# Will this change to a Trainium2 kernel pass its check?

The kernel runs 3 model parts in a row (switch, bloom560, glmedge) on the 8 cores of one Trainium2 chip. It is written with Tile and Bass and kept as a source tree under src/, which a build step joins into one file. The check builds it, runs it in the instruction-level simulator with the race detector on, and compares the outputs with a reference. The source before the change passes.

## The change

~~~diff
--- a/src/schedule.py
+++ b/src/schedule.py
@@ -2,7 +2,7 @@
 from src.common.exchange import blocks_to_rank0, exchange, gather_halves, on_rank0, rows_to_rank0
 from src.glmedge import sections as glm
 from src.switch import sections as switch
-from src.switch.fallback import fallback, read_flag
+from src.switch.fallback import fallback
 HEADS, ROWS = "R p S t -> S p R t", "R (S j) a f -> S (R j) a f"
 def run(k):
     a = k.a
@@ -11,10 +11,9 @@
         exchange(k, [(a.got1[:], a.mix1[:])], rearrange=HEADS)
         switch.dispatch(k)
         exchange(k, [(a.sent_in[:], a.sent[:])], rearrange=ROWS, sizes=dict(j=16))
-        flag = read_flag(k)
+        fallback(k)
         switch.expert(k)
         exchange(k, [(a.back_in[:], a.back[:])], rearrange=ROWS, sizes=dict(j=16))
-        fallback(k, flag)
         bloom.begin(k)
         flat = lambda tile: tile.rearrange("p r k t -> p r (k t)")
         gather_halves(k, [(flat(out[:]), a.z2t[:, c, :, :].rearrange("p k t -> p (k t)")) for c, out in enumerate((a.zall2_0, a.zall2_1))])
--- a/src/switch/fallback.py
+++ b/src/switch/fallback.py
@@ -38,9 +38,8 @@
         for lo, hi in WIDE:
             nc.tensor.matmul(a.ps[:, lo:hi], a.ident[:], a.fterm[:, i, lo:hi], start=False, stop=i == 1, skip_group_check=True)
     nc.vector.memset(a.comb[:], 0.0)
-def read_flag(k):
-    return k.nc.values_load(k.a.flag[0:1, 0:1], min_val=0, max_val=1)
-def fallback(k, flag):
+def fallback(k):
+    flag = k.nc.values_load(k.a.flag[0:1, 0:1], min_val=0, max_val=1)
     with k.tc.If(flag != 0, preferred_fallthrough_block=False):
         tokens(k)
         with k.tc.For_i(0, E, 1) as e:
--- a/src/switch/route.py
+++ b/src/switch/route.py
@@ -35,6 +35,7 @@
     dve.wait(nc.tensor, dve(v.tensor_copy(a.nrowb[:, 0:1], ps[:, 16:17])))
     pe.wait(v, pe(nc.tensor.matmul(ps[:, 17:18], a.blocks[:], a.nrowb[:, 0:1], start=True, stop=True)))
     dve(v.tensor_copy(a.nrow[:, 1:2], ps[:, 17:18]))
+    overflow(k)
 def receiver(k):
     a, v, dve = k.a, k.nc.vector, k.dve
     dve.wait(v, dve.n)
@@ -43,9 +44,7 @@
     dve.wait(v, dve(v.tensor_tensor(a.val[:, 0, :], a.val[:, 0, :], a.val[:, 1, :], op=ALU.mult)))
     dve.wait(v, dve(v.tensor_scalar(a.val[:, 0, :], a.val[:, 0, :], -1.0, None, op0=ALU.add)))
     v.tensor_scalar(a.compact[:, 0, :], a.count[:], a.val[:, 0, 0:1], None, op0=ALU.is_equal)
-    ready = dve(v.tensor_scalar(a.compact[:, 1, :], a.count[:], a.val[:, 0, 1:2], None, op0=ALU.is_equal))
-    overflow(k)
-    return ready
+    return dve(v.tensor_scalar(a.compact[:, 1, :], a.count[:], a.val[:, 0, 1:2], None, op0=ALU.is_equal))
 def overflow(k):
     a, v, dve = k.a, k.nc.vector, k.dve
     one = lambda i: a.ncmax[0:1, i : i + 1]
--- a/src/switch/sections.py
+++ b/src/switch/sections.py
@@ -84,10 +84,11 @@
         k, "switch_dispatch",
         pe="ps ident selg compact xo got1 wo1 sel h1 rhl zeros below mown mexp ones mall blocks nrowb",
         act="ps zeros junk_s rr",
-        dve="ps gown gownf mown rank sel pos16 selg gall mall mine mexp nrow nrowb cnt ncmax flag row16 val compact count comb expand h1 rr rhl",
+        dve="ps gown gownf mown rank sel pos16 selg gall mall mine mexp nrow nrowb cnt ncmax row16 val compact count comb expand h1 rr rhl",
     ):
         route.sender(k)
         route.counts(k)
+        finished(k, k.dve, "flag")
         touch(k, pe="wo1", act="sent", dve="h1", bank=6)
         warm(k, 6, 8)
         outproj.select(k, outproj.project(k))
~~~

## Review

The diff moves fallback(k) ahead of switch.expert, moves overflow from receiver to the end of a route function, and drops flag from one list while adding finished(k, k.dve, "flag"). What do the first 80 lines of src/switch/sections.py show of these names?

~~~text
$ cat -n src/switch/sections.py | sed -n '1,80p'
1	from src.bloom560 import load as bloom_load
2	from src.bloom560 import prepare
3	from src.common import columns, constants
4	from src.common.norm import LN_EXP
5	from src.common.order import finished, section
6	from src.common.warm import touch, warm
7	from src.switch import attention, experts, front, load, outproj, qkv, route
8	def attend(k):
9	    nc, a = k.nc, k.a
10	    with section(
11	        k, "switch_attention",
12	        pe="ps ident zeros x1all h1t r1h r1l w_qkv qa1 qb1 k1 p1 pt1 v1 nat1 flip",
13	        act="ps x1all junk_s r1 rb1 h1t w_qkv w_raw ga1f v1 s1 negm1 p1 pt1",
14	        dve="ps ga1 gm1 ga1f gm1f x1all junk_v r1 rb1 h1t w_qkv w_raw k1 qa1 qb1 row16 same16 count counti bias_a bias_b s1 negm1 pt1 rec1 nat1 mix1",
15	        pool=constants.ALL + " gx2 bx2 wext2 r1 r1h r1l v1 mix1 qa1 qb1",
16	    ):
17	        nc.scalar.preload_act_table_set(LN_EXP)
18	        ident, filled, late = constants.build(k)
19	        ones = k.pool(nc.gpsimd.memset(a.v1[:, :, :, 64:65], 1.0))
20	        for tile in (a.qa1, a.qb1, a.mix1):
21	            zeros = k.pool(nc.gpsimd.memset(tile[:], 0.0))
22	        left_out = prepare.zero(k)
23	        got_x = front.load_x(k, 0)
24	        got_c = columns.direct(k, a.ga1, "switch_g_a", 6)
25	        got_w = qkv.load_w(k, (1, 0))
26	        got_x |= front.load_x(k, 1)
27	        got_w |= qkv.load_w(k, (2,))
28	        k.find_index()
29	        got_b = load.load_bias(k)
30	        load.load_out_projection(k)
31	        load.load_own_tokens(k)
32	        route.load_gates(k)
33	        got_m = columns.direct(k, a.gm1, "switch_g_m", 6)
34	        load.load_expert(k)
35	        bloom_load.load_qkv(k, left_out)
36	        bloom_load.load_vectors(k)
37	        columns.load_turned(k)
38	        bloom_load.load_out_projection(k)
39	        bloom_load.load_up(k, (0,))
40	        k.pool.wait(nc.tensor, ident)
41	        ready, last = {}, {}
42	        for i in range(4):
43	            front.turn(k, got_x, ready, i)
44	            front.square(k, got_x, i, last)
45	        nc.vector.wait_ge(*got_c)
46	        gain = k.dve(nc.vector.tensor_copy(a.ga1f[:], a.ga1[:]))
47	        folded = qkv.fold_gain(k, got_w, gain, (0, 1))
48	        r0, terms = front.rstd(k, 0, last)
49	        k.pool.wait(nc.tensor, filled)
50	        warm(k, 3, 8)
51	        rb = front.rows(k, 0, terms)
52	        for i in (4, 5):
53	            front.square(k, got_x, i, last)
54	        k.pool.wait(nc.vector, zeros)
55	        keys = qkv.project(k, 1, 0, ready, folded)
56	        k.act.wait(nc.tensor, rb)
57	        queries = qkv.project(k, 0, 0, ready, folded)
58	        k.act.wait(nc.vector, rb)
59	        qkv.scale(k, 1, 0, keys)
60	        qkv.scale(k, 0, 0, queries)
61	        for i in range(4, 8):
62	            front.turn(k, got_x, ready, i)
63	        for i in (6, 7):
64	            front.square(k, got_x, i, last)
65	        r1, terms = front.rstd(k, 1, last)
66	        keys = qkv.project(k, 1, 1, ready, folded)
67	        rb = front.rows(k, 1, terms)
68	        folded_v = qkv.fold_gain(k, got_w, gain, (2,))
69	        k.act.wait(nc.tensor, rb)
70	        queries = qkv.project(k, 0, 1, ready, folded)
71	        k.act.wait(nc.vector, rb)
72	        qkv.scale(k, 1, 1, keys)
73	        qkv.scale(k, 0, 1, queries)
74	        queries = qkv.query_b(k)
75	        v0 = qkv.project_v(k, 0, folded_v, r0, ones, ready[6])
76	        v1 = qkv.project_v(k, 1, folded_v, r1, ones, ready[7])
77	        attention.attention(k, [(k.dve, queries), (k.pool, late)], v1, got_b)
78	        nc.vector.wait_ge(*got_m)
79	        k.dve(nc.vector.tensor_copy(a.gm1f[:], a.gm1[:]))
80	        constants.build_rows(k, late)
~~~

Those lines show the attention section only; finished and section come from src.common.order. What do lines 80 on of src/switch/sections.py issue after route.counts, and what does the expert section list?

~~~text
$ cat -n src/switch/sections.py | sed -n '80,150p'
80	        constants.build_rows(k, late)
81	def dispatch(k):
82	    a = k.a
83	    with section(
84	        k, "switch_dispatch",
85	        pe="ps ident selg compact xo got1 wo1 sel h1 rhl zeros below mown mexp ones mall blocks nrowb",
86	        act="ps zeros junk_s rr",
87	        dve="ps gown gownf mown rank sel pos16 selg gall mall mine mexp nrow nrowb cnt ncmax flag row16 val compact count comb expand h1 rr rhl",
88	    ):
89	        route.sender(k)
90	        route.counts(k)
91	        touch(k, pe="wo1", act="sent", dve="h1", bank=6)
92	        warm(k, 6, 8)
93	        outproj.select(k, outproj.project(k))
94	        finished(k, k.act, "sent")
95	        finished(k, k.dve, "sent")
96	        route.turn(k, route.receiver(k))
97	def expert(k):
98	    nc, a = k.nc, k.a
99	    with section(
100	        k, "switch_experts",
101	        pe="ps sent_in compact hc w_e_gate w_e_up hid1 w_e_down expand eo zeros ident vrows wraw2 ba2 wext2 bx2",
102	        act="ps zeros gm1f hc relu1 eo wraw2 ga2f wqkv2",
103	        dve="ps cols bias2 gm1f hc relu1 hid1 eo alibi2 slope2 ga2 gx2 gm2 bm2 ga2f gx2f gm2f bm2f wqkv2 wext2",
104	        pool="hid1 alibi2",
105	    ):
106	        touch(k, pe="compact", act="hc relu1", dve="hid1")
107	        tail = k.pool(nc.gpsimd.memset(a.hid1[:, :, experts.SLOTS :], 0.0))
108	        ready = experts.compaction(k)
109	        warm(k, 5, 3)
110	        k.pe.wait(nc.sync, k.pe.n)
111	        bloom_load.load_up(k, (1, 3, 4, 5, 6))
112	        aside = prepare.alongside(k)
113	        hid = experts.gate_up(k, ready, aside)
114	        for _ in aside:
115	            pass
116	        experts.expand(k, hid, experts.down(k, hid, tail))
117	        finished(k, k.act, "back")
118	        finished(k, k.dve, "back")
119	        prepare.biases(k)
~~~

The attention lines did not show overflow or the sender. Which function does the diff append overflow(k) to in src/switch/route.py, and which tiles and semaphores does overflow read and write?

~~~text
$ cat -n src/switch/route.py | sed -n '1,80p'
1	import concourse.bass as bass
2	from src.common.arena import BF
3	from src.common.kernel import ALU, AX, src
4	from src.switch.config import SLOTS, WINDOW
5	def load_gates(k):
6	    g, st, a = k.ins["switch_gates"], k.stream, k.a
7	    for b in range(4):
8	        st.load(a.gall, a.gall[32 * b : 32 * b + 32, :, :], src(g, 2048 * b, (8, 32), (256, 8), (1, 8)))
9	    st.load(a.gown, a.gown[:], src(g, k.pid_s * 256, (2048, 4), (8, 32), (1, 8)))
10	def sender(k):
11	    nc, a, v, dve, ps = k.nc, k.a, k.nc.vector, k.dve, k.a.bank(7)
12	    v.tensor_copy(a.gownf[:], a.gown[:])
13	    dve.wait(nc.tensor, dve(v.tensor_scalar(a.mown[:], a.gown[:], 0.0, None, op0=ALU.not_equal)))
14	    k.pe.wait(v, k.pe(nc.tensor.matmul(ps[:, 0:8], a.below[:], a.mown[:], start=True, stop=True)))
15	    dve.wait(v, dve(v.scalar_tensor_tensor(a.rank[:], ps[:, 0:8], 1.0, a.mown[:], op0=ALU.add, op1=ALU.mult)))
16	    dve.wait(v, dve(v.tensor_scalar(a.rank[:], a.rank[:], -1.0, None, op0=ALU.add)))
17	    wide = lambda x: x.unsqueeze(2).broadcast_to([128, 8, 16])
18	    for h in range(2):
19	        sel, pos = a.sel[:, h, :].rearrange("p (c j) -> p c j", c=8), a.pos16[:, h, :].unsqueeze(1).broadcast_to([128, 8, 16])
20	        last = v.tensor_tensor(sel, wide(a.rank[:]), pos, op=ALU.is_equal)
21	    dve.wait(v, dve(last))
22	    for h in range(2):
23	        sel, selg = (x[:, h, :].rearrange("p (c j) -> p c j", c=8) for x in (a.sel, a.selg))
24	        last = v.tensor_tensor(selg, sel, wide(a.gown[:]), op=ALU.mult)
25	    return dve(last)
26	def counts(k):
27	    nc, a, v, dve, pe, ps = k.nc, k.a, k.nc.vector, k.dve, k.pe, k.a.bank(7)
28	    dve.wait(v, dve(v.tensor_scalar(a.mall[:], a.gall[:], 0.0, None, op0=ALU.not_equal)))
29	    dve.wait(v, dve(v.tensor_copy(a.mine[:], a.mall[:, :, bass.ds(k.pid, 1)].rearrange("p r c -> p (r c)"))))
30	    dve.wait(nc.tensor, dve(v.tensor_copy(a.mexp[:], a.mine[:].unsqueeze(2).broadcast_to([128, 8, 16]))))
31	    nc.tensor.matmul(ps[:, 16:17], a.mexp[:].rearrange("p d j -> p (d j)"), a.ones[:, 0:1], start=True, stop=True)
32	    pe.wait(v, pe(nc.tensor.matmul(ps[0:1, 64:128], a.ones[:, 0:1], a.mall[:].rearrange("p r c -> p (r c)"), start=True, stop=True)))
33	    v.tensor_copy(a.nrow[:, 0:1], ps[:, 16:17])
34	    v.tensor_copy(a.cnt[0:1, :], ps[0:1, 64:128])
35	    dve.wait(nc.tensor, dve(v.tensor_copy(a.nrowb[:, 0:1], ps[:, 16:17])))
36	    pe.wait(v, pe(nc.tensor.matmul(ps[:, 17:18], a.blocks[:], a.nrowb[:, 0:1], start=True, stop=True)))
37	    dve(v.tensor_copy(a.nrow[:, 1:2], ps[:, 17:18]))
38	def receiver(k):
39	    a, v, dve = k.a, k.nc.vector, k.dve
40	    dve.wait(v, dve.n)
41	    v.tensor_scalar(a.val[:, 0, :], a.row16[:], a.nrow[:, 0:1], None, op0=ALU.is_lt)
42	    dve.wait(v, dve(v.tensor_scalar(a.val[:, 1, :], a.row16[:], a.nrow[:, 1:2], 1.0, op0=ALU.add, op1=ALU.add)))
43	    dve.wait(v, dve(v.tensor_tensor(a.val[:, 0, :], a.val[:, 0, :], a.val[:, 1, :], op=ALU.mult)))
44	    dve.wait(v, dve(v.tensor_scalar(a.val[:, 0, :], a.val[:, 0, :], -1.0, None, op0=ALU.add)))
45	    v.tensor_scalar(a.compact[:, 0, :], a.count[:], a.val[:, 0, 0:1], None, op0=ALU.is_equal)
46	    ready = dve(v.tensor_scalar(a.compact[:, 1, :], a.count[:], a.val[:, 0, 1:2], None, op0=ALU.is_equal))
47	    overflow(k)
48	    return ready
49	def overflow(k):
50	    a, v, dve = k.a, k.nc.vector, k.dve
51	    one = lambda i: a.ncmax[0:1, i : i + 1]
52	    v.tensor_reduce(one(9), a.cnt[0:1, :], axis=AX.X, op=ALU.max)
53	    dve.wait(v, dve(v.tensor_reduce(a.ncmax[0:1, 0:8], a.cnt[0:1, :].rearrange("p (r c) -> p c r", c=8), axis=AX.X, op=ALU.add)))
54	    dve.wait(v, dve(v.tensor_reduce(one(8), a.ncmax[0:1, 0:8], axis=AX.X, op=ALU.max)))
55	    dve.wait(v, dve(v.tensor_scalar(one(8), one(8), float(SLOTS), None, op0=ALU.is_gt)))
56	    dve.wait(v, dve(v.tensor_scalar(one(9), one(9), float(WINDOW), None, op0=ALU.is_gt)))
57	    dve.wait(v, dve(v.tensor_tensor(one(10), one(8), one(9), op=ALU.max)))
58	    dve(v.tensor_copy(a.flag[0:1, 0:1], one(10)))
59	def turn(k, ready):
60	    nc, a, v = k.nc, k.a, k.nc.vector
61	    bank = a.bank(7, dtype=BF)
62	    k.dve.wait(nc.tensor, ready)
63	    for h in range(2):
64	        nc.tensor.transpose(bank[:, 128 * h : 128 * h + 128], a.selg[:, h, :], a.ident[:])
65	        for s in range(2):
66	            last = nc.tensor.transpose(bank[:, 256 + 256 * s + 128 * h : 384 + 256 * s + 128 * h], a.compact[:, h, 128 * s : 128 * s + 128], a.ident[:])
67	    k.pe.wait(v, k.pe(last))
68	    v.tensor_copy(a.comb[:].rearrange("p h t -> p (h t)"), bank[:, 0:256])
69	    k.dve(v.tensor_copy(a.expand[:].rearrange("p s h t -> p (s h t)"), bank[:, 256:768]))
~~~

The attention lines did not show the fallback body. Which tiles and PSUM banks does src/switch/fallback.py read and write inside the If, and on which engines?

~~~text
$ cat -n src/switch/fallback.py | sed -n '1,80p'
1	import concourse.bass as bass
2	from src.common.arena import BF
3	from src.common.kernel import ACTF, ALU, chain
4	from src.switch.config import E, FT, KT
5	from src.switch.outproj import WIDE
6	def tokens(k):
7	    nc, a = k.nc, k.a
8	    nc.vector.tensor_scalar_mul(a.fh[:], a.h1[:], a.rr[:, 0:1])
9	    turned = a.bank(2, dtype=BF)[:, 0:768]
10	    for t in range(KT):
11	        nc.tensor.transpose(turned[:, 128 * t : 128 * t + 128], a.fh[:, t::KT], a.ident[:])
12	    for t in range(KT):
13	        nc.vector.tensor_scalar_mul(a.ft[:, t, :], turned[:, 128 * t : 128 * t + 128], a.gm1f[:, t : t + 1])
14	    nc.vector.memset(a.facc[:], 0.0)
15	def expert(k, e):
16	    nc, a, ins = k.nc, k.a, k.ins
17	    gate, up = (ins[f"switch_w_{name}"][bass.ds(e, 1), :, :].rearrange("e (p k) f -> p (e k) f", p=128) for name in ("gate", "up"))
18	    down = ins["switch_w_down"][bass.ds(e, 1), :, :].rearrange("e (k p) f -> p (e k) f", p=128)
19	    for m in range(FT):
20	        cols, out = slice(128 * m, 128 * m + 128), a.bank(3)
21	        nc.sync.dma_start(out=a.fw[:, 0, :, :], in_=gate[:, :, cols])
22	        nc.sync.dma_start(out=a.fw[:, 1, :, :], in_=up[:, :, cols])
23	        nc.sync.dma_start(out=a.fd[:], in_=down[:, m, :])
24	        for i in range(2):
25	            chain(nc, out[:, 128 * i : 128 * i + 128], ((a.fw[:, i, t, :], a.ft[:, t, :]) for t in range(KT)))
26	        nc.scalar.activation(a.frelu[:], out[:, 0:128], ACTF.Relu)
27	        nc.vector.tensor_tensor(a.fhid[:], a.frelu[:], out[:, 128:256], op=ALU.mult)
28	        for lo, hi in WIDE:
29	            nc.tensor.matmul(a.ps[:, 2048 + lo : 2048 + hi], a.fhid[:], a.fd[:, lo:hi], start=m == 0, stop=m == FT - 1)
30	    nc.vector.tensor_copy(a.fgate[:], a.gownf[:, bass.ds(e, 1)])
31	    for lo, hi in WIDE:
32	        nc.vector.scalar_tensor_tensor(a.facc[:, lo:hi], a.ps[:, 2048 + lo : 2048 + hi], a.fgate[:], a.facc[:, lo:hi], op0=ALU.mult, op1=ALU.add)
33	def add(k):
34	    nc, a = k.nc, k.a
35	    nc.vector.tensor_copy(a.fterm[:, 0, :], a.facc[:])
36	    nc.vector.tensor_tensor(a.fterm[:, 1, :], a.facc[:], a.fterm[:, 0, :], op=ALU.subtract)
37	    for i in range(2):
38	        for lo, hi in WIDE:
39	            nc.tensor.matmul(a.ps[:, lo:hi], a.ident[:], a.fterm[:, i, lo:hi], start=False, stop=i == 1, skip_group_check=True)
40	    nc.vector.memset(a.comb[:], 0.0)
41	def read_flag(k):
42	    return k.nc.values_load(k.a.flag[0:1, 0:1], min_val=0, max_val=1)
43	def fallback(k, flag):
44	    with k.tc.If(flag != 0, preferred_fallthrough_block=False):
45	        tokens(k)
46	        with k.tc.For_i(0, E, 1) as e:
47	            expert(k, e)
48	        add(k)
~~~

The attention lines showed that section and finished are imported from src.common.order. How do section and finished there express ordering to Tile?

~~~text
$ cat -n src/common/order.py | sed -n '1,80p'
1	from contextlib import contextmanager
2	class Counter:
3	    def __init__(self, tc, name, engine):
4	        self.sem, self.engine, self.n = tc.alloc_semaphore(name), engine, 0
5	        self.seen = {}
6	    def __call__(self, ins, by=1):
7	        ins.then_inc(self.sem, by)
8	        self.n += by
9	        return self.n
10	    def wait(self, engine, tick):
11	        if tick > self.seen.get(engine, 0):
12	            engine.wait_ge(self.sem, tick)
13	            self.seen[engine] = tick
14	    def reset(self):
15	        self.n, self.seen = 0, {}
16	def finished(k, counter, *names):
17	    k.early.setdefault((counter.sem, counter.n), []).extend(getattr(k.a, x)[:] for x in names)
18	@contextmanager
19	def section(k, name, **uses):
20	    counters = dict(pe=k.pe, act=k.act, dve=k.dve, pool=k.pool)
21	    for c in counters.values():
22	        c.reset()
23	    k.stream.reset()
24	    k.early, done = {}, {}
25	    with k.tc.tile_critical(name=name, done=done):
26	        yield
27	        for which, names in uses.items():
28	            c = counters[which]
29	            assert c.n, (name, which)
30	            done.setdefault((c.sem, c.n), []).extend(getattr(k.a, x)[:] for x in names.split())
31	        for key, tensors in (*k.early.items(), *k.stream.done.items()):
32	            done.setdefault(key, []).extend(tensors)
~~~

Order.py showed that section hands done to tile_critical, with a list of tiles under each pair of semaphore and count. Overflow runs on DVE ticks with cnt, ncmax and flag; the fallback writes fh, ft, fw, fd, facc, frelu, fhid, fgate, fterm, comb, banks 2 and 3, a.ps from column 2048 and a.ps from column lo. Hazards: overlaid fallback memory, PSUM banks, flag timing. Where are the fallback tiles, flag and comb placed?

~~~text
$ grep -rnE '\b(fh|ft|fw|fd|facc|frelu|fhid|fgate|fterm|comb|flag|ncmax|cnt|gownf)\b' src
src/bloom560/sections.py:13:        pe="ps comb back_in ident z2 zeros",
src/bloom560/sections.py:17:        touch(k, pe="comb", act="z2t", dve="y0b z2")
src/switch/fallback.py:8:    nc.vector.tensor_scalar_mul(a.fh[:], a.h1[:], a.rr[:, 0:1])
src/switch/fallback.py:11:        nc.tensor.transpose(turned[:, 128 * t : 128 * t + 128], a.fh[:, t::KT], a.ident[:])
src/switch/fallback.py:13:        nc.vector.tensor_scalar_mul(a.ft[:, t, :], turned[:, 128 * t : 128 * t + 128], a.gm1f[:, t : t + 1])
src/switch/fallback.py:14:    nc.vector.memset(a.facc[:], 0.0)
src/switch/fallback.py:21:        nc.sync.dma_start(out=a.fw[:, 0, :, :], in_=gate[:, :, cols])
src/switch/fallback.py:22:        nc.sync.dma_start(out=a.fw[:, 1, :, :], in_=up[:, :, cols])
src/switch/fallback.py:23:        nc.sync.dma_start(out=a.fd[:], in_=down[:, m, :])
src/switch/fallback.py:25:            chain(nc, out[:, 128 * i : 128 * i + 128], ((a.fw[:, i, t, :], a.ft[:, t, :]) for t in range(KT)))
src/switch/fallback.py:26:        nc.scalar.activation(a.frelu[:], out[:, 0:128], ACTF.Relu)
src/switch/fallback.py:27:        nc.vector.tensor_tensor(a.fhid[:], a.frelu[:], out[:, 128:256], op=ALU.mult)
src/switch/fallback.py:29:            nc.tensor.matmul(a.ps[:, 2048 + lo : 2048 + hi], a.fhid[:], a.fd[:, lo:hi], start=m == 0, stop=m == FT - 1)
src/switch/fallback.py:30:    nc.vector.tensor_copy(a.fgate[:], a.gownf[:, bass.ds(e, 1)])
src/switch/fallback.py:32:        nc.vector.scalar_tensor_tensor(a.facc[:, lo:hi], a.ps[:, 2048 + lo : 2048 + hi], a.fgate[:], a.facc[:, lo:hi], op0=ALU.mult, op1=ALU.add)
src/switch/fallback.py:35:    nc.vector.tensor_copy(a.fterm[:, 0, :], a.facc[:])
src/switch/fallback.py:36:    nc.vector.tensor_tensor(a.fterm[:, 1, :], a.facc[:], a.fterm[:, 0, :], op=ALU.subtract)
src/switch/fallback.py:39:            nc.tensor.matmul(a.ps[:, lo:hi], a.ident[:], a.fterm[:, i, lo:hi], start=False, stop=i == 1, skip_group_check=True)
src/switch/fallback.py:40:    nc.vector.memset(a.comb[:], 0.0)
src/switch/fallback.py:42:    return k.nc.values_load(k.a.flag[0:1, 0:1], min_val=0, max_val=1)
src/switch/fallback.py:43:def fallback(k, flag):
src/switch/fallback.py:44:    with k.tc.If(flag != 0, preferred_fallthrough_block=False):
src/switch/sections.py:87:        dve="ps gown gownf mown rank sel pos16 selg gall mall mine mexp nrow nrowb cnt ncmax flag row16 val compact count comb expand h1 rr rhl",
src/switch/route.py:12:    v.tensor_copy(a.gownf[:], a.gown[:])
src/switch/route.py:34:    v.tensor_copy(a.cnt[0:1, :], ps[0:1, 64:128])
src/switch/route.py:51:    one = lambda i: a.ncmax[0:1, i : i + 1]
src/switch/route.py:52:    v.tensor_reduce(one(9), a.cnt[0:1, :], axis=AX.X, op=ALU.max)
src/switch/route.py:53:    dve.wait(v, dve(v.tensor_reduce(a.ncmax[0:1, 0:8], a.cnt[0:1, :].rearrange("p (r c) -> p c r", c=8), axis=AX.X, op=ALU.add)))
src/switch/route.py:54:    dve.wait(v, dve(v.tensor_reduce(one(8), a.ncmax[0:1, 0:8], axis=AX.X, op=ALU.max)))
src/switch/route.py:58:    dve(v.tensor_copy(a.flag[0:1, 0:1], one(10)))
src/switch/route.py:68:    v.tensor_copy(a.comb[:].rearrange("p h t -> p (h t)"), bank[:, 0:256])
src/switch/plan.py:16:        ("sel", [2, 128], BF), ("comb", [2, 128], BF), ("compact", [2, 256], BF), ("expand", [2, 2, 128], BF),
src/switch/plan.py:32:    ("fh", [768], BF), ("ft", [6, 128], BF), ("facc", [768], F32), ("fw", [2, 6, 128], BF), ("fd", [768], BF), ("frelu", [128], F32),
src/switch/plan.py:33:    ("fhid", [128], BF), ("fgate", [1], F32), ("fterm", [2, 768], BF), end=A0 + 35_872,
src/switch/plan.py:41:    ("gown", [8], BF), ("gownf", [8], F32), ("gall", [8, 8], BF), ("mown", [8], BF), ("mall", [8, 8], BF), ("mine", [8], BF), ("mexp", [8, 16], BF),
src/switch/plan.py:42:    ("rank", [8], F32), ("val", [2, 2], F32), ("nrow", [2], F32), ("nrowb", [2], BF), ("cnt", [64], F32), ("selg", [2, 128], BF), ("ncmax", [12], F32), ("flag", [2], I32), end=WU2 + 65_536,
src/switch/combine.py:7:            last = nc.tensor.matmul(a.ps[:, lo:hi], a.comb[:, h, :], a.back_in[:, h, lo:hi], start=False, stop=h == 1, skip_group_check=True)
src/schedule.py:14:        flag = read_flag(k)
src/schedule.py:17:        fallback(k, flag)
~~~

The grep gave fallback's scratch as a stack in src/switch/plan.py with end=A0 + 35_872, flag in a stack with end=WU2 + 65_536, and comb beside sel. Which expert or dispatch tiles share those byte ranges in src/switch/plan.py?

~~~text
$ cat -n src/switch/plan.py | sed -n '1,43p'
1	from src.common.arena import A0, BF, F32, I32, WD2, WU2, stack
2	from src.switch.config import SLOTS
3	E0 = WD2
4	N0 = WU2 + 37_376
5	PLAN = {
6	    **stack(E0, ("w_e_gate", [6, 1536], BF), ("w_e_up", [6, 1536], BF), ("w_e_down", [12, 768], BF), end=WU2),
7	    **stack(N0, ("w_raw", [3, 6, 192], BF), ("w_qkv", [6, 3, 128], BF), ("wo1", [8, 768], BF), end=WU2 + 65_536),
8	    **stack(WU2 + 28_672, ("xo", [768], BF)),
9	    **stack(WU2 + 30_720, ("bias_a", [1920], BF), ("bias_b", [1408], BF), end=N0),
10	    **stack(A0, ("x1all", [8, 768], BF), ("h1t", [6, 1024], BF)),
11	    **stack(WU2 + 24_576, ("rb1", [1024], F32)),
12	    **stack(A0, ("s1", [2, 1024], F32), ("p1", [2, 1024], BF), ("pt1", [2, 1024], BF), ("nat1", [4, 64], BF)),
13	    **stack(A0 + 24_576, ("qa1", [1024], BF), ("k1", [1024], BF), ("v1", [8, 2, 65], BF), ("qb1", [512], BF), ("mix1", [8, 128], BF), ("got1", [8, 128], BF)),
14	    **stack(
15	        A0 + 35_872,
16	        ("sel", [2, 128], BF), ("comb", [2, 128], BF), ("compact", [2, 256], BF), ("expand", [2, 2, 128], BF),
17	        ("sent_in", [2, 768], BF), ("back_in", [2, 768], BF),
18	    ),
19	    **stack(WU2 + 21_504, ("junk_v", [768], BF), ("junk_s", [768], BF)),
20	    **stack(
21	        A0,
22	        ("h1", [768], BF), ("sent", [2, 768], BF), ("hc", [6, SLOTS], BF), ("hid1", [12, 192], BF), ("eo", [2, 768], BF),
23	        ("back", [2, 768], BF), ("relu1", [2, SLOTS], F32), end=A0 + 22_016,
24	    ),
25	    **stack(
26	        A0 + 48_160,
27	        ("r1", [8], F32), ("r1h", [8], BF), ("r1l", [8], BF), ("negm1", [12], F32), ("rec1", [4], F32), ("rr", [8], F32), ("rhl", [2], BF), end=A0 + 48_640,
28	    ),
29	}
30	FALLBACK = stack(
31	    A0 + 18_912,
32	    ("fh", [768], BF), ("ft", [6, 128], BF), ("facc", [768], F32), ("fw", [2, 6, 128], BF), ("fd", [768], BF), ("frelu", [128], F32),
33	    ("fhid", [128], BF), ("fgate", [1], F32), ("fterm", [2, 768], BF), end=A0 + 35_872,
34	)
35	ROUTE = stack(
36	    WU2 + 61_184,
37	    ("count", [256], F32),
38	    ("pos16", [2, 16], F32),
39	    ("row16", [2], F32),
40	    ("counti", [256], I32),
41	    ("gown", [8], BF), ("gownf", [8], F32), ("gall", [8, 8], BF), ("mown", [8], BF), ("mall", [8, 8], BF), ("mine", [8], BF), ("mexp", [8, 16], BF),
42	    ("rank", [8], F32), ("val", [2, 2], F32), ("nrow", [2], F32), ("nrowb", [2], BF), ("cnt", [64], F32), ("selg", [2, 128], BF), ("ncmax", [12], F32), ("flag", [2], I32), end=WU2 + 65_536,
43	)
~~~

The expert section calls src/switch/experts.py, not yet read. Which PSUM banks and SBUF tiles do compaction, gate_up, down and expand write?

~~~text
$ cat -n src/switch/experts.py | sed -n '1,69p'
1	from src.common.kernel import ACTF, ALU, chain
2	from src.switch.config import FT, KT, SLOTS
3	from src.switch.outproj import WIDE
4	def compaction(k):
5	    nc, a, pe = k.nc, k.a, k.pe
6	    ticks = []
7	    for bank, tiles in ((2, (0, 1)), (3, (2, 3)), (4, (4,)), (7, (5,))):
8	        outs = {t: a.bank(bank)[:, 256 * (t % 2) : 256 * (t % 2) + SLOTS] for t in tiles}
9	        for t in tiles:
10	            last = chain(nc, outs[t], ((a.sent_in[:, h, t::KT], a.compact[:, h, 0:SLOTS]) for h in range(2)))
11	        on_act = bank in (2, 4)
12	        eng, c = (nc.scalar, k.act) if on_act else (nc.vector, k.dve)
13	        pe.wait(eng, pe(last))
14	        for t in tiles:
15	            scale = a.gm1f[:, t : t + 1]
16	            ins = nc.scalar.activation(a.hc[:, t, :], outs[t], ACTF.Copy, scale=scale) if on_act else nc.vector.tensor_scalar_mul(a.hc[:, t, :], outs[t], scale)
17	            ticks.append((c, c(ins)))
18	    return ticks
19	def gate_up(k, ready, aside):
20	    nc, a, pe, dve, v, s = k.nc, k.a, k.pe, k.dve, k.nc.vector, k.nc.scalar
21	    ticks = []
22	    for c, tick in ready:
23	        c.wait(nc.tensor, tick)
24	    for m in range(FT):
25	        out, cols = a.bank((5, 6, 4, 7)[m % 4]), slice(128 * m, 128 * m + 128)
26	        if m >= 4:
27	            dve.wait(nc.tensor, ticks[m - 4])
28	        chain(nc, out[:, 0:SLOTS], ((a.w_e_gate[:, t, cols], a.hc[:, t, :]) for t in range(KT)))
29	        tick = pe(chain(nc, out[:, 256 : 256 + SLOTS], ((a.w_e_up[:, t, cols], a.hc[:, t, :]) for t in range(KT))))
30	        pe.wait(s, tick)
31	        if m >= 2:
32	            dve.wait(s, ticks[m - 2])
33	        k.act.wait(v, k.act(s.activation(a.relu1[:, m % 2, :], out[:, 0:SLOTS], ACTF.Relu)))
34	        ticks.append(dve(v.tensor_tensor(a.hid1[:, m, 0:SLOTS], a.relu1[:, m % 2, :], out[:, 256 : 256 + SLOTS], op=ALU.mult)))
35	        next(aside, None)
36	    return ticks
37	def down(k, hid, zeros):
38	    nc, a, pe = k.nc, k.a, k.pe
39	    k.pool.wait(nc.tensor, zeros)
40	    done = []
41	    for (lo, hi), low, high in zip(WIDE, (2, 3), (4, 7)):
42	        first, second = a.bank(low)[:, 0 : hi - lo], a.bank(high)[:, 0 : hi - lo]
43	        for m in range(FT):
44	            k.dve.wait(nc.tensor, hid[m])
45	            last = nc.tensor.matmul(first, a.hid1[:, m, 0:128], a.w_e_down[:, m, lo:hi], start=m == 0, stop=m == FT - 1)
46	        pe.wait(nc.scalar, pe(last))
47	        done.append((k.act, k.act(nc.scalar.copy(a.eo[:, 0, lo:hi], first))))
48	        for m in range(FT):
49	            part = second[64 * (m % 2) : 64 * (m % 2) + 64, :]
50	            last = nc.tensor.matmul(part, a.hid1[:, m, 128:192], a.w_e_down[:, m, lo:hi], start=m < 2, stop=m >= FT - 2)
51	        pe.wait(nc.vector, pe(last))
52	        done.append((k.dve, k.dve(nc.vector.tensor_copy(a.eo[:, 1, lo:hi], second))))
53	    return done
54	def expand(k, hid, done):
55	    nc, a, pe, dve = k.nc, k.a, k.pe, k.dve
56	    dve.wait(nc.tensor, hid[FT - 1])
57	    for (lo, hi), ready, banks in zip(WIDE, (done[:2], done[2:]), ((5, 6), (3, 3))):
58	        for c, tick in ready:
59	            c.wait(nc.tensor, tick)
60	        for h in range(2):
61	            out = a.bank(banks[h])[:, (hi - lo) * h * (lo > 0) : (hi - lo) * (h * (lo > 0) + 1)]
62	            last = chain(nc, out, ((a.expand[:, s, h, :], a.eo[:, s, lo:hi]) for s in range(2)))
63	            if lo == 0:
64	                eng, c, copy = (nc.vector, dve, nc.vector.tensor_copy) if h else (nc.scalar, k.act, nc.scalar.copy)
65	                pe.wait(eng, pe(last))
66	                c(copy(a.back[:, h, lo:hi], out))
67	        if lo:
68	            pe.wait(nc.scalar, pe(last))
69	            k.act(nc.scalar.copy(a.back[:, :, lo:hi], a.bank(3).rearrange("p (h f) -> p h f", h=2)))
~~~

The fallback accumulates onto a.ps with start=False, and src/switch/outproj.py supplies WIDE. What does it leave in PSUM, in h1 and in rr before the fallback?

~~~text
$ cat -n src/switch/outproj.py | sed -n '1,47p'
1	from src.common.arena import BF
2	from src.common.kernel import ACTF, ALU
3	from src.common.norm import mean_square
4	from src.switch.config import D, EPS
5	WIDE = ((0, 512), (512, 768))
6	def project(k):
7	    nc, a = k.nc, k.a
8	    ticks = []
9	    for lo, hi in WIDE:
10	        nc.tensor.matmul(a.ps[:, lo:hi], a.ident[:], a.xo[:, lo:hi], start=True, stop=False)
11	    for lo, hi in WIDE:
12	        for r in range(8):
13	            last = nc.tensor.matmul(a.ps[:, lo:hi], a.got1[:, r, :], a.wo1[:, r, lo:hi], start=False, stop=r == 7)
14	        ticks.append(k.pe(last))
15	    return ticks
16	def select(k, ticks):
17	    nc, a, pe, act, dve = k.nc, k.a, k.pe, k.act, k.dve
18	    v, s = nc.vector, nc.scalar
19	    pe.wait(s, ticks[0])
20	    squared = act(mean_square(nc, s, a.junk_s[:, 0:512], a.ps[:, 0:512], D, a.rr[:, 0:1]))
21	    act.wait(v, squared)
22	    cast = [dve(v.tensor_copy(a.h1[:, 0:512], a.ps[:, 0:512]))]
23	    pe.wait(v, ticks[1])
24	    cast.append(dve(v.tensor_copy(a.h1[:, 512:D], a.ps[:, 512:D])))
25	    dve.wait(s, cast[1])
26	    act.wait(v, act(mean_square(nc, s, a.junk_s[:, 512:D], a.ps[:, 512:D], D, a.rr[:, 1:2])))
27	    dve.wait(s, dve(v.tensor_scalar(a.rr[:, 0:1], a.rr[:, 0:1], a.rr[:, 1:2], EPS, op0=ALU.add, op1=ALU.add)))
28	    act.wait(s, act(s.activation(a.rr[:, 0:1], a.rr[:, 0:1], ACTF.Ln)))
29	    rstd = act(s.activation(a.rr[:, 0:1], a.rr[:, 0:1], ACTF.Exp, scale=-0.5))
30	    for (lo, hi), tick in zip(WIDE, cast):
31	        dve.wait(nc.tensor, tick)
32	        for h in range(2):
33	            last = nc.tensor.matmul(a.ps[:, 1024 * (h + 1) + lo : 1024 * (h + 1) + hi], a.sel[:, h, :], a.h1[:, lo:hi], start=True, stop=True)
34	    pe(last)
35	    act.wait(v, rstd)
36	    dve.wait(v, dve(v.tensor_copy(a.rhl[:, 0:1], a.rr[:, 0:1])))
37	    dve.wait(nc.tensor, dve(v.tensor_tensor(a.rhl[:, 1:2], a.rr[:, 0:1], a.rhl[:, 0:1], op=ALU.subtract)))
38	    for h in range(2):
39	        last = nc.tensor.matmul(a.bank(6)[:, 2 * h : 2 * h + 2], a.sel[:, h, :], a.rhl[:], start=True, stop=True)
40	    pe.wait(v, pe(last))
41	    dve.wait(v, dve(v.tensor_copy(a.rr[:, 2:6], a.bank(6)[:, 0:4])))
42	    terms = a.rr[:, 2:6].rearrange("p (h t) -> p h t", t=2)
43	    scaled = dve(v.tensor_tensor(a.rr[:, 6:8], terms[:, :, 0], terms[:, :, 1], op=ALU.add))
44	    for eng, c, h in ((s, act, 0), (v, dve, 1)):
45	        dve.wait(eng, scaled)
46	        rows, scale = a.ps[:, 1024 * (h + 1) : 1024 * (h + 1) + D], a.rr[:, 6 + h : 7 + h]
47	        c(s.activation(a.sent[:, h, :], rows, ACTF.Copy, scale=scale) if eng is s else v.tensor_scalar_mul(a.sent[:, h, :], rows, scale))
~~~

The grep placed a comb reader in src/switch/combine.py. The combine matmuls run with start=False on a.ps columns. What does the rest of src/switch/combine.py require?

~~~text
$ cat -n src/switch/combine.py | sed -n '1,12p'
1	from src.switch.outproj import WIDE
2	def combine(k):
3	    nc, a, pe = k.nc, k.a, k.pe
4	    ticks = []
5	    for lo, hi in WIDE:
6	        for h in range(2):
7	            last = nc.tensor.matmul(a.ps[:, lo:hi], a.comb[:, h, :], a.back_in[:, h, lo:hi], start=False, stop=h == 1, skip_group_check=True)
8	        ticks.append(pe(last))
9	    pe.wait(nc.vector, ticks[0])
10	    first = k.dve(nc.vector.tensor_copy(a.y0b[:, 0:512], a.ps[:, 0:512]))
11	    pe.wait(nc.scalar, ticks[1])
12	    return (k.dve, first), (k.act, k.act(nc.scalar.copy(a.y0b[:, 512:768], a.ps[:, 512:768])))
~~~

PLAN and FALLBACK give relu1 against fh as an open overlap; SLOTS was not shown. combine and fallback both accumulate on columns 0 to 768. What are SLOTS and WINDOW in src/switch/config.py?

~~~text
$ grep -rnE . src/switch/config.py
1:T, D, F, E = 1024, 768, 1536, 8
2:KT = D // 128
3:FT = F // 128
4:EPS = 1e-6
5:SLOTS = 176
6:WINDOW = 32
~~~

SLOTS is 176, so relu1 ends at A0 + 1536 + 3072 + 2112 + 4608 + 3072 + 3072 + 1408 = A0 + 18880, below fh at A0 + 18912. Columns 0 to 768 keep the residual, while expert uses banks 2 to 7. The expert section also uses src/bloom560/prepare.py. Which PSUM columns and tiles do alongside and biases touch, and does either touch columns 0 to 768?

~~~text
$ cat -n src/bloom560/prepare.py | sed -n '1,57p'
1	from src.bloom560.config import BIG, KIN
2	from src.common import columns
3	from src.common.arena import BF
4	from src.common.kernel import ACTF, ALU
5	def zero(k):
6	    a, g = k.a, k.nc.gpsimd
7	    for tile in (a.gx2, a.bx2):
8	        g.memset(tile[:], 0.0)
9	    return k.pool(g.memset(a.wext2[:, :, 4:6, :], 0.0))
10	def pad(k):
11	    a, v = k.a, k.nc.vector
12	    v.memset(a.qa2[64:128, :], 0.0)
13	    v.memset(a.qb2[0:64, :], 0.0)
14	    k.dve(v.memset(a.v2[:, :, :, 64:65], 1.0))
15	def alongside(k):
16	    a, g, v, s, pool, dve, act = k.a, k.nc.gpsimd, k.nc.vector, k.nc.scalar, k.pool, k.dve, k.act
17	    ints = a.alibi2[:, 1, :].bitcast(a.counti.dtype)
18	    pool.wait(v, pool(g.iota(ints, pattern=[[1, 1024]], base=-896, channel_multiplier=-1)))
19	    dve.wait(v, dve(v.tensor_scalar_mul(a.alibi2[:, 0, :], ints, a.slope2[:, 0:1])))
20	    yield
21	    scaled = dve(v.tensor_scalar_mul(a.alibi2[:, 1, :], ints, a.slope2[:, 1:2]))
22	    yield
23	    dve.wait(g, scaled)
24	    for h in range(2):
25	        out = a.alibi2[:, h, :]
26	        last = g.affine_select(out=out, in_=out, pattern=[[-1, 1024]], compare_op=ALU.is_ge, fill=-BIG, base=896, channel_multiplier=1)
27	    pool(last)
28	    for f, b in ((a.ga2f, a.ga2), (a.gx2f, a.gx2), (a.gm2f, a.gm2)):
29	        v.tensor_copy(f[:], b[:])
30	    cast = dve(v.tensor_copy(a.bm2f[:], a.bm2[:]))
31	    dve.wait(s, cast)
32	    dve.wait(v, cast)
33	    scaled = None
34	    for t in range(KIN + 1):
35	        if scaled is not None:
36	            act.wait(v, scaled)
37	            out = a.wqkv2[0:43, t - 1, :, :]
38	            dve(v.scalar_tensor_tensor(out, a.wext2[0:43, :, t - 1, :], a.gx2f[0:43, t - 1 : t], out, op0=ALU.mult, op1=ALU.add))
39	        if t < KIN:
40	            scaled = act(s.activation(a.wqkv2[:, t, :, :], a.wraw2[:, :, t, :], ACTF.Copy, scale=a.ga2f[:, t : t + 1]))
41	        yield
42	def biases(k):
43	    nc, a, v, pe, dve = k.nc, k.a, k.nc.vector, k.pe, k.dve
44	    pe.wait(v, pe(columns.turn(k, a.bank(7))))
45	    cols = dve(v.tensor_copy(a.cols[:], a.bank(7).bitcast(BF)[:, 0 : columns.NT]))
46	    dve.wait(nc.tensor, cols)
47	    for m in range(3):
48	        out = a.bank(7)[:, m : m + 1]
49	        for t in range(KIN):
50	            nc.tensor.matmul(out, a.wraw2[:, m, t, :], a.ba2[:, t : t + 1], start=t == 0, stop=False)
51	        for t in range(KIN):
52	            last = nc.tensor.matmul(out, a.wext2[0:43, m, t, :], a.bx2[0:43, t : t + 1], start=False, stop=t == KIN - 1)
53	    pe.wait(v, pe(last))
54	    dve.wait(v, cols)
55	    at = columns.AT["bloom560_b_q"]
56	    dve.wait(v, dve(v.tensor_tensor(a.bias2[:, 0:3], a.bank(7)[:, 0:3], a.cols[:, at : at + 3], op=ALU.add)))
57	    dve(v.tensor_scalar(a.bias2[:, 3:4], a.bias2[:, 0:1], 0.125, None, op0=ALU.mult))
~~~

prepare.py shows bank 7 and alibi2, wqkv2, wext2, cols and small columns, none at PSUM 0 to 768. The scratch overlap, overflow, PSUM and flag hazards have deciding lines; the waits at an If that is skipped remain open.

## Verdict

1. The change runs fallback before switch.expert, appends overflow to counts and lists flag at an early DVE value.
2. Overflow reads cnt (route.py 34, 52). Formerly receiver line 40 waited first. Now line 35 makes PE wait for the later nrowb tick, and line 36 makes DVE wait for PE; lines 13 to 15 order mown in the same way. Closed.
3. flag: route.py 58 is the last DVE tick before finished, so the key in order.py 17 is true, and section merges it into done. Closed.
4. Scratch: with SLOTS 176, relu1 ends at A0 + 18880 and fh begins at A0 + 18912. fterm ends at A0 + 33536, below sel and sent_in at A0 + 35872 onward. Closed.
5. PSUM: add accumulates on columns 0 to 768. experts.py 7, 25, 41 and 57, the warm bank 5 and prepare's bank 7 avoid them, so the sum survives until combine. Banks 2 to 5 are restarted by expert with start=True. comb is zeroed before combine, and expert reads expand instead. Closed.
6. The weightiest risk: an untaken If skips waits on the dispatch counts before expert reuses those semaphores. The lines read do not state how Tile merges them; the old If before bloom.begin had the same shape, which proves nothing. Open, and weighed as likely safe.

Forecast: passes.

## The check

~~~text
tile_stack_switch_bloom560_glmedge.py: 40 modules, 1545 lines
Relative error of output 0 in the simulator: 4.050e-03
Relative error of output 1 in the simulator: 6.743e-03
Relative error of output 2 in the simulator: 7.995e-03
1 passed
~~~

## What the pass rests on

The check passed, with relative errors 4.050e-03, 6.743e-03 and 7.995e-03; why it passed is not shown. The early key for flag is the count that the change adds. How do the changed lines of src/switch/sections.py place finished against sender and counts?

~~~text
$ cat -n src/switch/sections.py | sed -n '81,99p'
81	def dispatch(k):
82	    a = k.a
83	    with section(
84	        k, "switch_dispatch",
85	        pe="ps ident selg compact xo got1 wo1 sel h1 rhl zeros below mown mexp ones mall blocks nrowb",
86	        act="ps zeros junk_s rr",
87	        dve="ps gown gownf mown rank sel pos16 selg gall mall mine mexp nrow nrowb cnt ncmax row16 val compact count comb expand h1 rr rhl",
88	    ):
89	        route.sender(k)
90	        route.counts(k)
91	        finished(k, k.dve, "flag")
92	        touch(k, pe="wo1", act="sent", dve="h1", bank=6)
93	        warm(k, 6, 8)
94	        outproj.select(k, outproj.project(k))
95	        finished(k, k.act, "sent")
96	        finished(k, k.dve, "sent")
97	        route.turn(k, route.receiver(k))
98	def expert(k):
99	    nc, a = k.nc, k.a
~~~

Those lines show finished for flag at line 91, directly after route.counts at line 90, so its key holds the DVE count after overflow's copy. Is that count what keeps the reads of flag behind its write, once finished stands between sender and counts and nothing else moves?

finished at line 91 of src/switch/sections.py gives flag the DVE count reached after the copy at the end of overflow, and Tile makes the register loads of values_load wait for that count. With the key taken after route.sender, the count is lower by all ticks of counts and overflow. An engine without dispatch work of its own, likely SP, then loads flag before DVE has written it, so the run should fail on unwritten bytes of flag.

~~~diff
--- a/src/switch/sections.py
+++ b/src/switch/sections.py
@@ -87,8 +87,8 @@
         dve="ps gown gownf mown rank sel pos16 selg gall mall mine mexp nrow nrowb cnt ncmax row16 val compact count comb expand h1 rr rhl",
     ):
         route.sender(k)
+        finished(k, k.dve, "flag")
         route.counts(k)
-        finished(k, k.dve, "flag")
         touch(k, pe="wo1", act="sent", dve="h1", bank=6)
         warm(k, 6, 8)
         outproj.select(k, outproj.project(k))
~~~

The build likely succeeds, then a register load of flag, likely on SP, should report uninitialized bytes before DVE writes them. If that check stays silent, a RaceCondition on flag is the next likeliest message.

~~~text
tile_stack_switch_bloom560_glmedge.py: 40 modules, 1545 lines
E   concourse.bass_interp.WorkerRaceCondition: Worker process crashed during simulation: 1 (exit code 1), 2 (exit code 1), 3 (exit code 1), 4 (exit code 1), 5 (exit code 1), 6 (exit code 1), 7 (exit code 1), 8 (exit code 1)
E   Worker 1 raised bass_rust.RaceCondition: Single-core race (core 0)
E   READ(timed_kernel/flag_169) without proper synchronization with prior op WRITE(timed_kernel/flag_169) which is DVE instruction #94, but this READ is only synchronized with DVE instructions through #80.
E   Prior Instruction I-1166 : DVE TensorCopy wait:S[dve]>=60 out=[dt.int32@timed_kernel/flag_169_set:[[2, 1], [1, 1]]] in=[dt.float32@timed_kernel/ncmax_168_set+10:[[12, 1], [1, 1]]]  update:S[dve]++1 layer=timed_kernel
E   Current Instruction I-1268 :  SP TensorLoad wait:S[dve]>=50 out=[R[SP_tmp_load_timed_kernel/flag_169_1263]] in=[dt.int32@timed_kernel/flag_169_set:[[2, 1], [1, 1]]]  update:S[SP_sequencer_88]++1 layer=timed_kernel
E   Prior WRITE AP: PhysicalAccessPattern(ap=[[2, 1], [1, 1]], offset=0, dtype=dt.int32, dynamic_ap_info=None, memref='timed_kernel/flag_169', memsetref='timed_kernel/flag_169_set', shape_register=None, bass_ap=None)
E   Current READ AP: PhysicalAccessPattern(ap=[[2, 1], [1, 1]], offset=0, dtype=dt.int32, dynamic_ap_info=None, memref='timed_kernel/flag_169', memsetref='timed_kernel/flag_169_set', shape_register=None, bass_ap=None)
E   Shadow view of prior WRITE:534
E   Shadow view of current READ:534
E   Prior Instruction Traceback:
E     File "test_sim_stack_switch_bloom560_glmedge.py", line 1161, in test_tile_stack_switch_bloom560_glmedge
E       _rtest()
E     File "test_sim_stack_switch_bloom560_glmedge.py", line 867, in test_tile_stack_switch_bloom560_glmedge
E       _ret = tile_stack_switch_bloom560_glmedge_kernel(tc, ins, outs)
E     File "src/main.py:29, in tile_stack_switch_bloom560_glmedge_kernel
E       schedule__run(k)
E     File "src/schedule.py:12, in schedule__run
E       switch_sections__dispatch(k)
E     File "src/switch/sections.py:91, in switch_sections__dispatch
E       switch_route__counts(k)
E     File "src/switch/route.py:38, in switch_route__counts
E       switch_route__overflow(k)
E     File "src/switch/route.py:57, in switch_route__overflow
E       dve(v.tensor_copy(a.flag[0:1, 0:1], one(10)))
E   Current Instruction Traceback:
E     File "test_sim_stack_switch_bloom560_glmedge.py", line 1161, in test_tile_stack_switch_bloom560_glmedge
E       _rtest()
E     File "test_sim_stack_switch_bloom560_glmedge.py", line 867, in test_tile_stack_switch_bloom560_glmedge
E       _ret = tile_stack_switch_bloom560_glmedge_kernel(tc, ins, outs)
E     File "src/main.py:29, in tile_stack_switch_bloom560_glmedge_kernel
E       schedule__run(k)
E     File "src/schedule.py:14, in schedule__run
E       switch_fallback__fallback(k)
E     File "src/switch/fallback.py:42, in switch_fallback__fallback
E       flag = k.nc.values_load(k.a.flag[0:1, 0:1], min_val=0, max_val=1)
E     File "concourse/bass.py", line 1948, in values_load
E     File "concourse/bass.py", line 1929, in values_load_multi_w_load_instructions
E   caused by RuntimeError: in instruction I-1268: OpDebugInfo(OpDebugInfoData { op_name: None, tensorizer_id: None, filename: Some("tile_stack_switch_bloom560_glmedge.py"), lineno: Some(288), bass_funcname: Some("switch_fallback__fallback"), kernel_name: Some("test_tile_stack_switch_bloom560_glmedge:timed_kernel"), 
E   (The other workers' errors are in this exception's `raised`, and on stderr.)
1 failed
~~~

## Why

In the changed kernel, `finished(k, k.dve, "flag")` in `src/switch/sections.py` follows `route.counts`, so flag's key holds the DVE count that the last copy of `overflow` in `src/switch/route.py` reaches; that version passed. With only that call moved ahead of `route.counts`, SP's load of flag waited for dve >= 50, while the copy into flag itself waited for dve >= 60, and worker 1 raised RaceCondition on flag. The runs do not isolate why the rest of the move passed, including the `If`.

The try slipped in expecting unwritten bytes first: the message names the copy, DVE #94, as the prior write, and the read as synchronized only through #80.

In these versions, flag's load raced when its listed DVE count came before the copy into flag, and held when that count came at or after the copy.

Read before the verdict: src/switch/sections.py:1-80, src/switch/sections.py:80-150, src/switch/route.py:1-80, src/switch/fallback.py:1-80, src/common/order.py:1-80, src/switch/plan.py:1-43, src/switch/experts.py:1-69, src/switch/outproj.py:1-47, src/switch/combine.py:1-12, src/bloom560/prepare.py:1-57.
